# Will this change to a Trainium2 kernel pass its check?

The kernel runs 3 model parts in a row (pe, gru, lumina) on the 8 cores of one Trainium2 chip. It is written with Tile and Bass and kept as a source tree under src/, which a build step joins into one file. The check builds it, runs it in the instruction-level simulator with the race detector on, and compares the outputs with a reference. The source before the change passes.

## The change

~~~diff
--- a/src/common/vectors.py
+++ b/src/common/vectors.py
@@ -33,7 +33,7 @@
     flat = ap[:, :].flatten() if len(ap.shape) == 2 else ap[:]
     return flat.rearrange("(r p) -> r p", p=P)
 def load_early(k, batch):
-    sb, ins, engine = k.sb, k.ins, k.nc.scalar
+    sb, ins, engine = k.sb, k.ins, k.nc.gpsimd
     batch.load(engine, sb.v_ga[:, :], ins["pe_g_a"][:].rearrange("(p c) -> p c", c=8))
     batch.load(engine, sb.v_ba[:, :], ins["pe_b_a"][:].rearrange("(p c) -> p c", c=8))
     for i, name in enumerate(("pe_b_q", "pe_b_k", "pe_b_v")):
--- a/src/pe/attention.py
+++ b/src/pe/attention.py
@@ -5,7 +5,7 @@
 BANKS_MAX, BANKS_SCORE, BANKS_OUT, BANKS_EARLY = banks.of("max")[::2], banks.of("score"), banks.of("out"), banks.of("tile")
 JOBS = [(j, h) for j in range(len(CHUNKS)) for h in range(2)]
 LEAD = 1
-EARLY = 2
+EARLY = 1
 LATER = (1, 3)
 class State:
     def __init__(self, k):
@@ -89,9 +89,9 @@
     maxes = s.maxes
     units = [unit for job in JOBS for unit in units_of(job)]
     later = {}
-    for _ in range(5):
+    for call in p.beside:
         maxes.pop(0)()
-    p.rest()
+        call()
     for _ in range(LEAD):
         maxes.pop(0)()
     for i in range(len(units) + 2 + LATER[-1]):
@@ -101,7 +101,7 @@
             maxes.pop(0)()
         if 2 <= i < len(units) + 2:
             job, t, tiles = units[i - 2]
-            k.pe.after(k.dve, p.values[2] if t + tiles > 8 else None)
+            k.pe.after(k.dve, p.values[min((t + tiles - 1) // 4, 2)])
             value(k, s, job, t, tiles)
             if t + tiles == TILES:
                 later[i + LATER[0]] = lambda job=job: invert(k, s, job)
--- a/src/pe/first.py
+++ b/src/pe/first.py
@@ -1,12 +1,14 @@
-from src.common import banks, rope, tables
+from src.common import banks, rope
+from src.common.warm import warm
 from src.pe import attention, norm, project
 from src.pe.config import CHUNKS, TILES, by_block
 IDLE = {0: 10, 1: 3, 2: 3, 3: 3}
-def blank(k):
-    nc, sb = k.nc, k.sb
-    k.pool.chain(nc.gpsimd.memset(sb.pe_va[:, :, 64:192], 1.0))
-    k.pool.chain(nc.gpsimd.memset(sb.pe_qa[64:128, :, :], 0.0))
-    return k.pool.chain(nc.gpsimd.memset(sb.pe_ka[64:128, :, :], 1.0))
+def blank(k, i):
+    sb, j, h = k.sb, i // 2 % 2, i % 2
+    cols = slice(640 * j, 640 * j + 640)
+    part, value = ((sb.pe_qa[64:128, h, cols], 0.0), (sb.pe_ka[64:128, h, cols], 1.0), (sb.pe_va[:, 5 * h : 5 * h + 5, 64:192], 1.0))[i // 4]
+    k.pool.after(k.pool, k.pool.n)
+    return k.pool.chain(k.nc.gpsimd.memset(part, value))
 class First:
     def __init__(self, k, loads):
         self.k, self.loads, self.n, self.p = k, loads, norm.Norm(), project.Chunks()
@@ -15,6 +17,7 @@
         for t in tiles:
             norm.stats(self.k, self.n, t, self.loads.x[t])
             norm.rows(self.k, self.n, t)
+            self.p.blank = blank(self.k, t)
     def scale(self, t):
         norm.scale(self.k, self.n, t)
     def turn(self, t):
@@ -27,8 +30,8 @@
         self.k.pe.after(self.k.dve, self.scaled)
     def product(self, i, which):
         project.product(self.k, self.p, i, CHUNKS[i], which)
-    def value_product(self, i):
-        self.marks[i] = project.value_product(self.k, self.p, i, CHUNKS[i])
+    def value_product(self, i, *tiles):
+        self.marks[i] = project.value_product(self.k, self.p, i, CHUNKS[i], tiles)
     def values(self, i):
         project.values(self.k, self.p, i, CHUNKS[i], self.marks[i], self.bias)
     def spread(self, i):
@@ -41,8 +44,6 @@
         project.turn(self.k, self.p, i, CHUNKS[i], self.tables[i], which, line or self.k.act, bank)
 def run(k, loads):
     f = First(k, loads)
-    f.p.blank = blank(k)
-    tables.use(k, tables.GATES)
     loads.consts.done(k.pe)
     f.stats(0, 1)
     for t in range(3):
@@ -56,6 +57,7 @@
     f.fold()
     f.spread(0)
     f.turn(4)
+    warm(k, project.BANK_SPARE, 5)
     f.scale(5)
     f.stats(6)
     f.ready(0)
@@ -70,41 +72,39 @@
     f.stats(8)
     f.scale(7)
     f.turn(7)
-    f.value_product(0)
+    f.value_product(0, 0, 1, 2, 3)
     f.table(1)
     f.stats(9)
     f.spread(2)
     f.scale(8)
     f.turn(8)
+    f.scale(9)
+    f.rotate(0, 1)
     f.ready(1)
     f.product(1, 1)
-    f.scale(9)
     f.turn(9)
-    f.rotate(0, 1)
     f.rotate(0, 0, line=k.dve)
+    f.product(1, 0)
     f.values(0)
-    f.product(1, 0)
     f.table(2)
     f.rotate(1, 1)
     s = attention.begin(k, f.p, f.n)
     s.early(k, 2)
     f.ready(2)
     f.product(2, 1)
-    s.early(k, 2)
+    f.rotate(1, 0)
+    s.early(k, 1)
+    f.product(2, 0)
     f.rotate(2, 1)
-    f.product(2, 0)
-    s.early(k, 2)
-    f.value_product(1)
-    s.early(k, 2)
-    f.rotate(1, 0)
-    f.values(1)
-    f.value_product(2)
+    s.early(k, 1)
     p = f.p
-    k.norms, p.last, p.angles = f.n, f.marks[2], f.tables[2]
-    def rest():
+    k.norms, p.tables = f.n, f.tables[2]
+    def last():
         k.pe.after(k.act, k.act.n)
         f.rotate(2, 0, project.BANK_SPARE)
+        f.values(1)
+        f.value_product(2, 0, 1)
         f.values(2)
-    p.rest = rest
+    p.beside = (lambda: None, lambda: f.value_product(1, 0, 1), lambda: f.value_product(1, 2, 3), lambda: None, last)
     return p, s
 
--- a/src/pe/layer.py
+++ b/src/pe/layer.py
@@ -17,7 +17,8 @@
     loads = Loads(k)
     load.x_tiles(k, loads.x)
     consts.load(k, loads.consts)
-    load.projection_weights(k, loads.qkv, loads.x[0])
+    tables.use(k, tables.GATES)
+    load.projection_weights(k, loads.qkv)
     vectors.load_early(k, loads.early)
     load.angles(k, loads.angles)
     vectors.load_late(k, loads.late)
@@ -29,7 +30,7 @@
     for key, out, in_ in (*load.output_weights(k), *load.up_weights(k), *load.down_weights(k)[:4]):
         k.stream.push(key, out, in_)
     projected, s = first.run(k, loads)
-    k.pe.after(k.act, projected.angles)
+    k.pe.after(k.act, projected.tables)
     k.cols = vectors.turn(k, loads.late, project.BANK_SPARE)
     silu = mod.condition(k, (k.pool, k.cols))
     attention.run(k, projected, s)
--- a/src/pe/load.py
+++ b/src/pe/load.py
@@ -13,8 +13,7 @@
     mine = x[bass.ds(k.pid, 1)]
     batch.load(nc.sync, sb.pe_xo[:, 0], mine[0:1, 0:8].squeeze(0))
     batch.load(nc.sync, sb.pe_xo[0:32, 1], mine[0:1, 8:10].squeeze(0))
-def projection_weights(k, batch, first):
-    first.done(k.act)
+def projection_weights(k, batch):
     for i, name in enumerate(("pe_w_q", "pe_w_k", "pe_w_v")):
         batch.load(k.nc.scalar, k.sb.w_qkv[:, i], k.ins[name][:, :].rearrange("(p k) n -> p k n", k=8))
 def output_weights(k):
--- a/src/pe/project.py
+++ b/src/pe/project.py
@@ -40,12 +40,12 @@
     before = s.turns.get((i - 2, which))
     k.act.after(k.dve, before.raw if before else None)
     s.raw[i, which] = k.act.mark(nc.scalar.activation(out=sb.pe_qb[:, i % 2, which, 0:n], in_=ps, func=ACT.Identity, bias=sb.v_cqk[:, which : which + 1], scale=1.0))
-def value_product(k, s, i, chunk):
+def value_product(k, s, i, chunk, tiles):
     nc, sb = k.nc, k.sb
     _, _, t0, n, _, _ = chunk
     ps = sb.bank(BANK_V)[:, 0:n]
     k.pe.after(k.dve, s.values.get(i - 1))
-    for t in range(n // P):
+    for t in tiles:
         for c in range(KC):
             at = t0 + t * P
             inst = nc.tensor.matmul(ps[:, t * P : (t + 1) * P], lhsT=sb.pe_hT[:, c, at : at + P], rhs=sb.w_qkv[:, 2, c], start=(c == 0), stop=(c == KC - 1))
~~~

## Review

The diff rewrites the schedule of src/pe/first.py: blank is split into parts, value_product takes tiles, and warm is called on project.BANK_SPARE. This look reads lines 1-80 of the old file. In which order do the products, turns, values and the blank run now, and which marks does each use?

~~~text
$ cat -n src/pe/first.py | sed -n '1,80p'
1	from src.common import banks, rope, tables
2	from src.pe import attention, norm, project
3	from src.pe.config import CHUNKS, TILES, by_block
4	IDLE = {0: 10, 1: 3, 2: 3, 3: 3}
5	def blank(k):
6	    nc, sb = k.nc, k.sb
7	    k.pool.chain(nc.gpsimd.memset(sb.pe_va[:, :, 64:192], 1.0))
8	    k.pool.chain(nc.gpsimd.memset(sb.pe_qa[64:128, :, :], 0.0))
9	    return k.pool.chain(nc.gpsimd.memset(sb.pe_ka[64:128, :, :], 1.0))
10	class First:
11	    def __init__(self, k, loads):
12	        self.k, self.loads, self.n, self.p = k, loads, norm.Norm(), project.Chunks()
13	        self.angles, self.marks, self.tables = rope.Tables(k.sb.pe_angx, project.BANK_SPARE), {}, {}
14	    def stats(self, *tiles):
15	        for t in tiles:
16	            norm.stats(self.k, self.n, t, self.loads.x[t])
17	            norm.rows(self.k, self.n, t)
18	    def scale(self, t):
19	        norm.scale(self.k, self.n, t)
20	    def turn(self, t):
21	        norm.turn(self.k, self.n, t, banks.of("tile"), project.BANK_SPARE, IDLE.get(t, 0))
22	    def fold(self):
23	        self.scaled, self.bias = project.fold(self.k, self.loads.qkv, self.loads.early)
24	    def ready(self, i):
25	        self.k.pe.after(self.k.act, self.bias)
26	        self.k.pe.after(self.k.act, self.n.copied[min(4 * i + 3, TILES - 1)])
27	        self.k.pe.after(self.k.dve, self.scaled)
28	    def product(self, i, which):
29	        project.product(self.k, self.p, i, CHUNKS[i], which)
30	    def value_product(self, i):
31	        self.marks[i] = project.value_product(self.k, self.p, i, CHUNKS[i])
32	    def values(self, i):
33	        project.values(self.k, self.p, i, CHUNKS[i], self.marks[i], self.bias)
34	    def spread(self, i):
35	        sb, c = self.k.sb, CHUNKS[i]
36	        self.loads.angles.done(self.k.pool)
37	        self.make = self.angles.spread(self.k, [(sb.pe_angn[:, a, c[0] : c[0] + c[1]], by_block(out, c)) for a, out in enumerate((sb.pe_cosT, sb.pe_sinT))])
38	    def table(self, i):
39	        self.tables[i] = self.make()
40	    def rotate(self, i, which, bank=None, line=None):
41	        project.turn(self.k, self.p, i, CHUNKS[i], self.tables[i], which, line or self.k.act, bank)
42	def run(k, loads):
43	    f = First(k, loads)
44	    f.p.blank = blank(k)
45	    tables.use(k, tables.GATES)
46	    loads.consts.done(k.pe)
47	    f.stats(0, 1)
48	    for t in range(3):
49	        f.scale(t)
50	        f.turn(t)
51	        f.stats(t + 2)
52	    f.scale(3)
53	    f.turn(3)
54	    f.stats(5)
55	    f.scale(4)
56	    f.fold()
57	    f.spread(0)
58	    f.turn(4)
59	    f.scale(5)
60	    f.stats(6)
61	    f.ready(0)
62	    f.product(0, 1)
63	    f.turn(5)
64	    f.table(0)
65	    f.product(0, 0)
66	    f.stats(7)
67	    f.spread(1)
68	    f.scale(6)
69	    f.turn(6)
70	    f.stats(8)
71	    f.scale(7)
72	    f.turn(7)
73	    f.value_product(0)
74	    f.table(1)
75	    f.stats(9)
76	    f.spread(2)
77	    f.scale(8)
78	    f.turn(8)
79	    f.ready(1)
80	    f.product(1, 1)
~~~

Lines 44-80 show blank emitted once before the first stats, and value_product(0) emitted once for a chunk; ready waits for bias, copied and scaled (lines 24-27), while the waits inside the products, turns and values stay open. project.py decides those of the products and values, so from the diff hunk this look reads it. What do product, value_product, values and turn wait on, and in which banks do they write?

~~~text
$ cat -n src/pe/project.py | sed -n '1,80p'
1	from src.common import banks, rope
2	from src.common.names import ACT, ALU, P
3	from src.pe.config import KC
4	BANK_Q, BANK_K, BANKS_TURN, BANK_V, BANK_SPARE = (banks.of(n) for n in ("q", "k", "pair", "v", "spare"))
5	def fold(k, weights, early):
6	    nc, sb = k.nc, k.sb
7	    weights.done(k.pe)
8	    early.done(k.pe)
9	    ps, pv = sb.bank(BANK_Q), sb.bank(BANK_K)[:, 0:P]
10	    for i in range(2):
11	        for c in range(KC):
12	            nc.tensor.matmul(ps[:, i : i + 1], lhsT=sb.w_qkv[:, i, c], rhs=sb.v_ba[:, c : c + 1], start=(c == 0), stop=False)
13	        inst = nc.tensor.matmul(ps[:, i : i + 1], lhsT=sb.v_bqkv[:, i], rhs=sb.k_ones[0:1, 0:1], start=False, stop=True)
14	    qk = k.pe.mark(inst)
15	    for c in range(KC):
16	        nc.tensor.matmul(pv, lhsT=sb.v_ba[:, c : c + 1].broadcast_to([P, P]), rhs=sb.w_qkv[:, 2, c], start=(c == 0), stop=False)
17	    v = k.pe.mark(nc.tensor.matmul(pv, lhsT=sb.k_ones[0:1, :], rhs=sb.v_bqkv[:, 2], start=False, stop=True))
18	    early.done(k.dve)
19	    gains = k.dve.mark(nc.vector.tensor_copy(sb.v_gaf[:, :], sb.v_ga[:, :]))
20	    k.dve.after(k.pe, qk)
21	    nc.vector.tensor_copy(sb.v_cqk[:, :], ps[:, 0:2])
22	    k.act.after(k.pe, v)
23	    bias = k.act.mark(nc.scalar.copy(sb.pe_cvb[:, :], pv))
24	    k.dve.after(k.pe, v)
25	    k.dve.after(k.dve, gains)
26	    for c in range(KC):
27	        inst = nc.vector.tensor_scalar_mul(sb.w_qkv[:, :, c], sb.w_qkv[:, :, c], sb.v_gaf[:, c : c + 1])
28	    return k.dve.mark(inst), bias
29	class Chunks:
30	    def __init__(self):
31	        self.raw, self.turns, self.values = {}, {}, {}
32	def product(k, s, i, chunk, which):
33	    nc, sb = k.nc, k.sb
34	    _, _, t0, n, _, _ = chunk
35	    ps = sb.bank((BANK_Q, BANK_K)[which])[:, 0:n]
36	    k.pe.after(k.act, s.raw.get((i - 1, which)))
37	    for c in range(KC):
38	        inst = nc.tensor.matmul(ps, lhsT=sb.w_qkv[:, which, c], rhs=sb.pe_hT[:, c, t0 : t0 + n], start=(c == 0), stop=(c == KC - 1))
39	    k.act.after(k.pe, k.pe.mark(inst))
40	    before = s.turns.get((i - 2, which))
41	    k.act.after(k.dve, before.raw if before else None)
42	    s.raw[i, which] = k.act.mark(nc.scalar.activation(out=sb.pe_qb[:, i % 2, which, 0:n], in_=ps, func=ACT.Identity, bias=sb.v_cqk[:, which : which + 1], scale=1.0))
43	def value_product(k, s, i, chunk):
44	    nc, sb = k.nc, k.sb
45	    _, _, t0, n, _, _ = chunk
46	    ps = sb.bank(BANK_V)[:, 0:n]
47	    k.pe.after(k.dve, s.values.get(i - 1))
48	    for t in range(n // P):
49	        for c in range(KC):
50	            at = t0 + t * P
51	            inst = nc.tensor.matmul(ps[:, t * P : (t + 1) * P], lhsT=sb.pe_hT[:, c, at : at + P], rhs=sb.w_qkv[:, 2, c], start=(c == 0), stop=(c == KC - 1))
52	    return k.pe.mark(inst)
53	def turn(k, s, i, chunk, tables, which, line, bank=None):
54	    sb = k.sb
55	    _, _, t0, n, _, _ = chunk
56	    cols, dst = slice(t0, t0 + n), (sb.pe_qa, sb.pe_ka)[which]
57	    k.dve.after(k.act, tables)
58	    before, t1, t2 = s.turns.get((i - 1, which)), sb.pe_t1[:, which, 0:n], sb.pe_t2[:, which, 0:n]
59	    mark = rope.products(k, sb.pe_qb[:, i % 2, which, 0:n], (k.act, s.raw[i, which]), sb.pe_cosT[:, cols], sb.pe_sinT[:, cols], t1, t2, before.turned if before else None)
60	    if before:
61	        before.hold(k.pe)
62	    outs = [(slice(0, 64), dst[0:64, 0, cols], line), (slice(64, 128), dst[0:64, 1, cols], line)]
63	    s.turns[i, which] = rope.add(k, mark, BANKS_TURN[which] if bank is None else bank, n, t1, t2, outs)
64	def values(k, s, i, chunk, mark, bias):
65	    nc, sb = k.nc, k.sb
66	    _, _, t0, n, _, _ = chunk
67	    ps = sb.bank(BANK_V)[:, 0:n].rearrange("p (t f) -> p t f", f=P)
68	    a, tiles = t0 // P, n // P
69	    k.dve.after(k.pe, mark)
70	    k.dve.after(k.act, bias)
71	    for h, at in ((0, 0), (1, 192)):
72	        add = sb.pe_cvb[:, 64 * h : 64 * h + 64].unsqueeze(1).broadcast_to([P, tiles, 64])
73	        inst = nc.vector.tensor_tensor(out=sb.pe_va[:, a : a + tiles, at : at + 64], in0=ps[:, :, 64 * h : 64 * h + 64], in1=add, op=ALU.add)
74	    s.values[i] = k.dve.mark(inst)
~~~

project.py shows value_product waits the DVE mark of values(i - 1), products wait the act mark of the chunk before, and fold writes BANK_Q and BANK_K. The attention hunk changes EARLY, p.rest and the values wait, so attention.py follows. What does early() use, how many maxes are popped, and where do the scores wait for turns, blank and values?

~~~text
$ cat -n src/pe/attention.py | sed -n '1,80p'
1	from src.common import banks, softmax, tables
2	from src.common.names import AXIS, P
3	from src.pe.config import CHUNKS, SCALE, TILES
4	PIECES = ((0, 512), (512, 768))
5	BANKS_MAX, BANKS_SCORE, BANKS_OUT, BANKS_EARLY = banks.of("max")[::2], banks.of("score"), banks.of("out"), banks.of("tile")
6	JOBS = [(j, h) for j in range(len(CHUNKS)) for h in range(2)]
7	LEAD = 1
8	EARLY = 2
9	LATER = (1, 3)
10	class State:
11	    def __init__(self, k):
12	        self.max_ring, self.score_ring = softmax.Pass(BANKS_MAX), softmax.Pass(BANKS_SCORE)
13	        self.early_ring = softmax.Pass(BANKS_EARLY)
14	        self.rows, self.scored, self.weighed, self.inverse, self.divided = {}, {}, {}, {}, {}
15	        self.first, self.maxes = [], []
16	        for i, job in enumerate(JOBS):
17	            first, second, finish = max_units(k, self, job, self.early_ring if i < EARLY else self.max_ring)
18	            (self.first if i < EARLY else self.maxes).extend(first)
19	            self.maxes += [*second, finish]
20	    def early(self, k, count):
21	        for _ in range(count):
22	            self.first.pop(0)()
23	def max_units(k, s, job, ring):
24	    sb, nc = k.sb, k.nc
25	    j, h = job
26	    _, _, t0, n, _, _ = CHUNKS[j]
27	    tiles = n // P
28	    def unit(t, i):
29	        k0, width = PIECES[i]
30	        softmax.max_unit(k, (ring, s.max_ring)[i], sb.pe_qa[:, h, t0 + t * P : t0 + (t + 1) * P], sb.pe_ka[:, h], k0, width, sb.pe_m2[:, h, t, i : i + 1])
31	    def finish():
32	        m = sb.pe_m1[:, h, 0:tiles]
33	        k.dve.after(*s.max_ring.read[s.max_ring.count - 1])
34	        mark = k.dve.mark(nc.vector.reduce_max(out=m, in_=sb.pe_m2[:, h, 0:tiles], axis=AXIS.X))
35	        s.rows[job] = softmax.max_rows(k, m, mark, tiles, s.max_ring, sb.pe_qa[64:65, h, t0 : t0 + n], k.dve)
36	    return [lambda t=t: unit(t, 0) for t in range(tiles)], [lambda t=t: unit(t, 1) for t in range(tiles)], finish
37	def units_of(job):
38	    tiles = 512 // CHUNKS[job[0]][3]
39	    return [(job, t, tiles) for t in range(0, TILES, tiles)]
40	def score(k, s, job, t, tiles):
41	    sb, (j, h) = k.sb, job
42	    _, _, t0, n, _, _ = CHUNKS[j]
43	    probs = (sb.pe_PT0, sb.pe_PT1)[h]
44	    if t == 0:
45	        k.pe.after(k.dve, s.rows[job])
46	    free = (k.pe, s.weighed.get((j - 1, h, t + tiles - 1)))
47	    keys = [sb.pe_ka[:, h, u * P : (u + 1) * P] for u in range(t, t + tiles)]
48	    s.scored[job, t] = softmax.score_unit(k, s.score_ring, sb.pe_qa[:, h, t0 : t0 + n], keys, n, SCALE, probs[:, t : t + tiles, 0:n], free)
49	def value(k, s, job, t, tiles):
50	    sb, (j, h) = k.sb, job
51	    n = CHUNKS[j][3]
52	    probs = (sb.pe_PT0, sb.pe_PT1)[h]
53	    if t == 0:
54	        k.pe.after(k.dve, s.divided.get((j - 1, h)))
55	    for u in range(t, t + tiles):
56	        s.weighed[j, h, u] = softmax.value_unit(k, sb.bank(BANKS_OUT[h])[:, 0:n], sb.pe_va[:, u, h * P : h * P + P], probs[:, u, 0:n], s.scored[job, t], u == 0, u == TILES - 1)
57	def invert(k, s, job):
58	    sb, (j, h) = k.sb, job
59	    n = CHUNKS[j][3]
60	    mine, sums = softmax.halves(h == 1)
61	    k.act.after(k.pe, s.weighed[j, h, TILES - 1])
62	    k.act.after(k.dve, s.divided.get((j - 1, h)))
63	    k.act.chain(softmax.log(k, sb.pe_ln[mine, 0:n], sb.bank(BANKS_OUT[h])[sums, 0:n]))
64	    s.inverse[job] = k.act.mark(softmax.inverse(k, sb.pe_rl[mine, 0:n], sb.pe_ln[mine, 0:n]))
65	def divide(k, s, job):
66	    sb, (j, h) = k.sb, job
67	    _, _, _, n, each, own = CHUNKS[j]
68	    mine = softmax.halves(h == 1)[0]
69	    src = sb.bank(BANKS_OUT[h])[mine, 0:n].rearrange("p (c w) -> p c w", w=each)
70	    rec = sb.pe_rl[mine, 0:n].rearrange("p (c w) -> p c w", w=each)
71	    k.dve.after(k.act, s.inverse[job])
72	    s.divided[job] = k.dve.mark(k.nc.vector.tensor_mul(sb.pe_mix[mine, :, own : own + each], src, rec))
73	    if h == 1:
74	        k.pool.after(k.dve, s.divided[job])
75	        k.x.scatter(f"mix{j}", sb.pe_mixall[:, :, own : own + each], sb.pe_mix[:, :, own : own + each])
76	def begin(k, p, n):
77	    for which in range(2):
78	        p.turns[0, which].hold(k.pe)
79	    k.pe.after(k.pool, p.blank)
80	    k.pe.after(k.act, n.copied[TILES - 1])
~~~

attention.py lines 4 and 28 to 36 show that unit(t, 0) reads keys up to column 512 of pe_ka and unit(t, 1) the following 768; finish writes row 64 of pe_qa, after the max ring. begin waits turns[0], p.blank and copied[9]. Lines after 80 are missing. What does run wait on before its maxes, and what does it issue after the five units?

~~~text
$ cat -n src/pe/attention.py | sed -n '76,125p'
76	def begin(k, p, n):
77	    for which in range(2):
78	        p.turns[0, which].hold(k.pe)
79	    k.pe.after(k.pool, p.blank)
80	    k.pe.after(k.act, n.copied[TILES - 1])
81	    return State(k)
82	def run(k, p, s):
83	    for i in (1, 2):
84	        p.turns[i, 1].hold(k.pe)
85	    for which in range(2):
86	        k.pe.after(k.act, p.raw[2, which])
87	    k.pe.after(*s.early_ring.read[s.early_ring.count - 1])
88	    tables.use(k, tables.ATTENTION)
89	    maxes = s.maxes
90	    units = [unit for job in JOBS for unit in units_of(job)]
91	    later = {}
92	    for _ in range(5):
93	        maxes.pop(0)()
94	    p.rest()
95	    for _ in range(LEAD):
96	        maxes.pop(0)()
97	    for i in range(len(units) + 2 + LATER[-1]):
98	        if i < len(units):
99	            score(k, s, *units[i])
100	        if maxes:
101	            maxes.pop(0)()
102	        if 2 <= i < len(units) + 2:
103	            job, t, tiles = units[i - 2]
104	            k.pe.after(k.dve, p.values[2] if t + tiles > 8 else None)
105	            value(k, s, job, t, tiles)
106	            if t + tiles == TILES:
107	                later[i + LATER[0]] = lambda job=job: invert(k, s, job)
108	                later[i + LATER[1]] = lambda job=job: divide(k, s, job)
109	        if i in later:
110	            later[i]()
111	    return s
~~~

attention.py lines 92-104 run five maxes and then p.rest(); the value wait was values[2] only when t + tiles > 8. Hazards so far: BANK_V or BANK_SPARE shared with the max, score or tile banks; lost readers of p.last and p.angles; the blank timing. This grep asks: which banks carry which names, and who uses them or those attributes?

~~~text
$ grep -rnE 'banks\.of|^BANKS? *=|"(spare|tile|pair|max)"|\.last\b|\.angles\b|\.beside|def warm|warm\(|def of\(|\.x\[|tables\.use|w_qkv|load_early|pe_xo|BANK_SPARE, *[0-9]' src
src/pe/first.py:13:        self.angles, self.marks, self.tables = rope.Tables(k.sb.pe_angx, project.BANK_SPARE), {}, {}
src/pe/first.py:16:            norm.stats(self.k, self.n, t, self.loads.x[t])
src/pe/first.py:21:        norm.turn(self.k, self.n, t, banks.of("tile"), project.BANK_SPARE, IDLE.get(t, 0))
src/pe/first.py:36:        self.loads.angles.done(self.k.pool)
src/pe/first.py:37:        self.make = self.angles.spread(self.k, [(sb.pe_angn[:, a, c[0] : c[0] + c[1]], by_block(out, c)) for a, out in enumerate((sb.pe_cosT, sb.pe_sinT))])
src/pe/first.py:45:    tables.use(k, tables.GATES)
src/pe/first.py:103:    k.norms, p.last, p.angles = f.n, f.marks[2], f.tables[2]
src/pe/norm.py:33:    warm(k, spare, idle)
src/pe/output.py:4:BANKS, BANKS_OWN, BANKS_NORM = banks.of("wo"), banks.of("own"), banks.of("norm")
src/pe/output.py:13:            nc.tensor.transpose(ps[:, i, 0:P], sb.pe_xo[:, 0, c * P : (c + 1) * P], sb.k_ident[:, :])
src/pe/output.py:14:            inst = nc.tensor.transpose(ps[:, i, P:OWN], sb.pe_xo[0:32, 1, c * P : (c + 1) * P], sb.k_ident[0:32, 0:32])
src/pe/layer.py:14:        self.angles, self.own = Batch(tc, "angles"), Batch(tc, "own")
src/pe/layer.py:20:    load.projection_weights(k, loads.qkv, loads.x[0])
src/pe/layer.py:21:    vectors.load_early(k, loads.early)
src/pe/layer.py:22:    load.angles(k, loads.angles)
src/pe/layer.py:28:    loads.x[TILES - 1].done(k.sp)
src/pe/layer.py:32:    k.pe.after(k.act, projected.angles)
src/pe/layer.py:41:    warm(k, attention.BANKS_SCORE[1], 12)
src/pe/layer.py:52:            warm(k, banks.of("warm_wo"), 4)
src/pe/layer.py:55:            warm(k, banks.of("warm_wo"), 4)
src/pe/layer.py:57:    tables.use(k, tables.GELU)
src/pe/layer.py:59:    tables.use(k, tables.GATES)
src/pe/mlp.py:6:BANKS, BANKS_DOWN, BANKS_ROWS = banks.of("up"), banks.of("down"), banks.of("rows0")
src/pe/project.py:4:BANK_Q, BANK_K, BANKS_TURN, BANK_V, BANK_SPARE = (banks.of(n) for n in ("q", "k", "pair", "v", "spare"))
src/pe/project.py:12:            nc.tensor.matmul(ps[:, i : i + 1], lhsT=sb.w_qkv[:, i, c], rhs=sb.v_ba[:, c : c + 1], start=(c == 0), stop=False)
src/pe/project.py:16:        nc.tensor.matmul(pv, lhsT=sb.v_ba[:, c : c + 1].broadcast_to([P, P]), rhs=sb.w_qkv[:, 2, c], start=(c == 0), stop=False)
src/pe/project.py:27:        inst = nc.vector.tensor_scalar_mul(sb.w_qkv[:, :, c], sb.w_qkv[:, :, c], sb.v_gaf[:, c : c + 1])
src/pe/project.py:38:        inst = nc.tensor.matmul(ps, lhsT=sb.w_qkv[:, which, c], rhs=sb.pe_hT[:, c, t0 : t0 + n], start=(c == 0), stop=(c == KC - 1))
src/pe/project.py:51:            inst = nc.tensor.matmul(ps[:, t * P : (t + 1) * P], lhsT=sb.pe_hT[:, c, at : at + P], rhs=sb.w_qkv[:, 2, c], start=(c == 0), stop=(c == KC - 1))
src/pe/plan.py:6:    ("w_qkv", W_QKV, (P, 3, 8, P), BF, "start", "qkv"),
src/pe/plan.py:34:    ("pe_xo", A0 + 44544, (P, 2, 1024), BF, "att", "att"),
src/pe/attention.py:5:BANKS_MAX, BANKS_SCORE, BANKS_OUT, BANKS_EARLY = banks.of("max")[::2], banks.of("score"), banks.of("out"), banks.of("tile")
src/pe/attention.py:88:    tables.use(k, tables.ATTENTION)
src/pe/load.py:14:    batch.load(nc.sync, sb.pe_xo[:, 0], mine[0:1, 0:8].squeeze(0))
src/pe/load.py:15:    batch.load(nc.sync, sb.pe_xo[0:32, 1], mine[0:1, 8:10].squeeze(0))
src/pe/load.py:19:        batch.load(k.nc.scalar, k.sb.w_qkv[:, i], k.ins[name][:, :].rearrange("(p k) n -> p k n", k=8))
src/gru/layer.py:22:        self.last = mark
src/gru/layer.py:24:    g, late = entry.g, output.Output(k, 2, 1, banks.of("late"))
src/gru/layer.py:27:        warm(k, banks.of("warm_gru"), 2)
src/gru/layer.py:32:    steps.run(k, g, entry.last, {0: start, 4: beside((angles, fold.shift)), 5: seed}, fills)
(75 lines in all)
~~~

The grep gave 40 of 75 lines: w_qkv sits at W_QKV in src/pe/plan.py with lifetime start to qkv, and layer.py lines 20 and 32 use the changed calls; the bank numbers behind the names were not listed. From the layer.py hunk: what waits for the qkv lifetime to end, and which marks does the code after first.run use?

~~~text
$ cat -n src/pe/layer.py | sed -n '1,66p'
1	from src.common import banks, consts, tables, vectors
2	from src.common.lines import Batch
3	from src.common.warm import warm
4	from src.gru import layer as gru_layer
5	from src.lumina import layer as lumina_layer
6	from src.lumina import load as lumina_load
7	from src.lumina import mod
8	from src.pe import attention, first, load, mlp, output, project
9	from src.pe.config import TILES
10	class Loads:
11	    def __init__(self, k):
12	        tc = k.tc
13	        self.early, self.late, self.consts, self.qkv = (Batch(tc, n) for n in ("early", "late", "consts", "qkv"))
14	        self.angles, self.own = Batch(tc, "angles"), Batch(tc, "own")
15	        self.x = [Batch(tc, f"x{t}") for t in range(TILES)]
16	def start(k):
17	    loads = Loads(k)
18	    load.x_tiles(k, loads.x)
19	    consts.load(k, loads.consts)
20	    load.projection_weights(k, loads.qkv, loads.x[0])
21	    vectors.load_early(k, loads.early)
22	    load.angles(k, loads.angles)
23	    vectors.load_late(k, loads.late)
24	    return loads
25	def run(k):
26	    nc, sb = k.nc, k.sb
27	    loads = start(k)
28	    loads.x[TILES - 1].done(k.sp)
29	    for key, out, in_ in (*load.output_weights(k), *load.up_weights(k), *load.down_weights(k)[:4]):
30	        k.stream.push(key, out, in_)
31	    projected, s = first.run(k, loads)
32	    k.pe.after(k.act, projected.angles)
33	    k.cols = vectors.turn(k, loads.late, project.BANK_SPARE)
34	    silu = mod.condition(k, (k.pool, k.cols))
35	    attention.run(k, projected, s)
36	    k.sp.after(k.pe, projected.turns[2, 0].turned)
37	    k.sp.after(k.dve, projected.turns[2, 0].raw)
38	    load.own_rows(k, loads.own)
39	    for key, out, in_ in (*load.down_weights(k)[4:], *lumina_load.mod_weights(k)[:1]):
40	        k.stream.push(key, out, in_)
41	    warm(k, attention.BANKS_SCORE[1], 12)
42	    mod_loads = lumina_load.mod_weights(k)
43	    k.x.arrived(k.sp, "mix2")
44	    for (key, out, in_), free in zip(mod_loads[1:3], ((k.pe, s.weighed[2, 1, 9]), (k.dve, s.divided[2, 1]))):
45	        k.stream.push(key, out, in_, [free])
46	    x_mark = output.own_transposed(k, loads.own, (s.max_ring.read[s.max_ring.count - 1],) * 2)
47	    k.stream.push(*mod_loads[3], [(k.dve, x_mark)])
48	    def idle(i):
49	        if i == 0:
50	            k.pe.after(k.dve, s.divided[2, 1])
51	            mod.columns(k, silu, (6, 7))
52	            warm(k, banks.of("warm_wo"), 4)
53	        else:
54	            k.mod = mod.columns(k, silu, (0, 1, 2, 3, 4, 5, 8))
55	            warm(k, banks.of("warm_wo"), 4)
56	    h2 = output.run(k, x_mark, s, idle)
57	    tables.use(k, tables.GELU)
58	    act, x2_mark = mlp.up(k, h2, (mod.BANK, mod.send(k, k.mod, h2)))
59	    tables.use(k, tables.GATES)
60	    for line in (k.act, k.dve):
61	        k.x.departed(line, k.x.sent)
62	    gru_layer.prefetch(k, lumina_load.projection_weights(k))
63	    lumina_layer.prefetch_early(k)
64	    k.gains = mod.gains(k)
65	    entry = gru_layer.Entry(k, gru_layer.small_loads(k, [(k.pe, k.wo_done)]))
66	    angles = lumina_layer.Angles(k)
~~~

layer.py 36-40: SP waits turns[2, 0].turned and .raw, then loads own rows, down weights and the first mod weight; no wait on value_product(2), which in the diff is now emitted after rotate(2, 0). p.last is absent from it. The w_qkv line of the grep leads to src/pe/plan.py: which tiles overlap w_qkv, pe_xo, pe_qa, pe_ka and pe_va?

~~~text
$ cat -n src/pe/plan.py | sed -n '1,60p'
1	from src.common.names import BF, F32, P
2	W_QKV, W_O, W_UP, W_DN, A0 = 4096, 10240, 26624, 92160, 157696
3	X_TILES = W_DN + 45056
4	DN_HEAD = 16
5	ROWS = (
6	    ("w_qkv", W_QKV, (P, 3, 8, P), BF, "start", "qkv"),
7	    ("w_o", W_O, (P, 8, 1024), BF, "start", "wo"),
8	    ("w_up", W_UP, (P, 8, 8, 512), BF, "start", "up"),
9	    ("w_dn", W_DN, (P, DN_HEAD, 1024), BF, "start", "down"),
10	    ("w_dn_tail", W_DN + DN_HEAD * 2048, (P, 32 - DN_HEAD, 1024), BF, "att", "down"),
11	    ("pe_x", X_TILES, (P, 10, 1024), BF, "start", "qkv"),
12	    ("pe_hT", A0, (P, 8, 1280), BF, "start", "qkv"),
13	    ("pe_hn", W_DN + 32768, (P, 4, 1024), BF, "start", "qkv"),
14	    ("pe_qb", A0 + 20736, (P, 2, 2, 512), BF, "start", "qkv"),
15	    ("pe_t1", A0 + 26624, (P, 2, 512), BF, "start", "qkv"),
16	    ("pe_t2", W_DN + 40960, (P, 2, 512), BF, "start", "qkv"),
17	    ("pe_cvb", A0 + 28672, (P, P), F32, "start", "qkv"),
18	    ("pe_qa", A0 + 29184, (P, 2, 1280), BF, "start", "att"),
19	    ("pe_ka", A0 + 34304, (P, 2, 1280), BF, "start", "att"),
20	    ("pe_va", A0 + 39424, (P, 10, 256), BF, "start", "att"),
21	    ("pe_cosT", A0 + 44544, (P, 1280), BF, "start", "qkv"),
22	    ("pe_sinT", A0 + 47104, (P, 1280), BF, "start", "qkv"),
23	    ("pe_mixall", A0 + 49664, (P, 8, 160), BF, "start", "wo"),
24	    ("v_bqkv", A0 + 53504, (1, 3, P), BF, "start", "qkv"),
25	    ("pe_angn", A0 + 52224, (P, 2, 10, 32), BF, "start", "qkv"),
26	    ("pe_angx", W_DN + 43008, (P, 8, 2, 32, 2), BF, "start", "qkv"),
27	    ("pe_PT0", A0, (P, 10, 512), BF, "att", "att"),
28	    ("pe_PT1", A0 + 10240, (P, 10, 512), BF, "att", "att"),
29	    ("pe_m2", A0 + 20480, (P, 2, 4, 2), F32, "att", "att"),
30	    ("pe_m1", A0 + 20608, (P, 2, 4), BF, "att", "att"),
31	    ("pe_ln", A0 + 20672, (P, 512), F32, "att", "att"),
32	    ("pe_rl", A0 + 22720, (P, 512), F32, "att", "att"),
33	    ("pe_mix", A0 + 24768, (P, 8, 160), BF, "att", "wo"),
34	    ("pe_xo", A0 + 44544, (P, 2, 1024), BF, "att", "att"),
35	    ("pe_xT", A0 + 52224, (P, 8, 160), BF, "att", "wo"),
36	    ("pe_x2", A0, (P, 8, 160), F32, "wo", "down"),
37	    ("pe_x2b", A0 + 5120, (P, 8, 160), BF, "wo", "wo"),
38	    ("pe_c", A0 + 7680, (P, 8, 160), F32, "wo", "wo"),
39	    ("pe_sq", A0 + 12800, (P, 8, 160), BF, "wo", "wo"),
40	    ("pe_h2", A0 + 15360, (P, 8, 160), BF, "wo", "up"),
41	    ("pe_rstd", A0 + 17920, (P, 2, 160), F32, "wo", "wo"),
42	    ("pe_hid", A0 + 29184, (P, 32, 160), BF, "up", "down"),
43	    ("pe_y0", A0 + 19200, (P, 8, 160), BF, "down", "l_att"),
44	    ("pe_y0n", A0 + 21760, (P, 2, 1024), BF, "down", "l_qkv"),
45	)
~~~

plan.py line 6 places w_qkv at 4096 with 3 * 8 * 128 bf16 values, 6144 bytes, so to 10240, for lifetime start to qkv; PT0 and PT1 lie over pe_hT. The mod_weights of layer.py come from the lumina folder, whose plan must give their addresses. Which lumina tile lies in 4096 to 10240, and for which lifetime?

~~~text
$ cat -n src/lumina/plan.py | sed -n '1,45p'
1	from src.common.names import BF, F32, P
2	from src.pe.plan import A0, W_DN
3	W0 = 68608
4	V0 = 4096
5	L0, L1 = A0, A0 + 29184 + 18048
6	ROWS = (
7	    ("l_w_qkv", W0, (P, 12, 576), BF, "down", "l_qkv"),
8	    ("l_w_o", W0 + 13824, (P, 2, 1536), BF, "down", "l_wo"),
9	    ("l_w_mod0", A0 + 29184, (P, 12, 640), BF, "wo", "wo"),
10	    ("l_w_mod3", A0 + 44544, (P, 12, 128), BF, "wo", "wo"),
11	    ("l_w_mod1", 4096, (P, 12, 256), BF, "att", "wo"),
12	    ("l_w_mod2", A0 + 20736, (P, 12, 128), BF, "wo", "wo"),
13	    ("l_w_gate", W0 + 47616, (P, 12, 512), BF, "gru", "l_ff"),
14	    ("l_w_up", W0 + 59904, (P, 12, 512), BF, "gru", "l_ff"),
15	    ("l_w_down", W0 + 72192, (P, 4, 1536), BF, "gru", "l_down"),
16	    ("l_silu", 3264, (P, 12), BF, "start", "wo"),
17	    ("l_modown", 3296, (P, 9), F32, "start", "gru"),
18	    ("l_mod", 3360, (P, 8, 9), F32, "start", "end"),
19	    ("l_g1", 3648, (P, 12), F32, "start", "end"),
20	    ("l_g2", 3712, (P, 12), F32, "start", "end"),
21	    ("l_th", 3776, (P, 12), F32, "start", "gru"),
22	    ("l_c0", 3872, (P, 12), F32, "start", "gru"),
23	    ("l_nT", L0 + 1536, (P, 6, 32), BF, "l_in", "l_in"),
24	    ("l_cx", L0 + 1920, (P, 6, 32), F32, "l_in", "l_in"),
25	    ("l_sqx", L0 + 2688, (P, 6, 32), BF, "l_in", "l_in"),
26	    ("l_rx", L0 + 3072, (P, 2, 32), F32, "l_in", "l_in"),
27	    ("l_nall", L0 + 7680, (P, 8, 6, 32), BF, "up", "l_qkv"),
28	    ("l_sh", 3936, (P, 12), BF, "start", "end"),
29	    ("l_brow", W0 + 22272, (P, 576), BF, "gru", "l_qkv"),
30	    ("l_f0", L0 + 5120, (P, 576), F32, "gru", "l_in"),
31	    ("l_f1", L0 + 10752, (P, 576), F32, "gru", "l_in"),
32	    ("l_f2", L0 + 13056, (P, 576), F32, "gru", "l_in"),
33	    ("l_f3", L0 + 15360, (P, 576), F32, "gru", "l_in"),
34	    ("l_f4", L0 + 52480, (P, 576), F32, "gru", "l_in"),
35	    ("l_f5", W0 + 19968, (P, 576), F32, "gru", "l_in"),
36	    ("l_xT", L1, (P, 6, 32), BF, "l_in", "l_wo"),
37	    ("l_angx", W0 + 84480, (P, 8, 2, 32, 2), BF, "gru", "l_in"),
38	    ("l_angn", L0 + 7424, (P, 2, 2, 32), BF, "up", "l_in"),
39	    ("l_cosT", W0 + 86784, (P, 256), BF, "gru", "l_qkv"),
40	    ("l_sinT", W0 + 87296, (P, 256), BF, "gru", "l_qkv"),
41	    ("l_recv", V0, (P, 8, 384), BF, "l_in", "l_down"),
42	    ("l_h2all", V0 + 6144, (P, 8, 12, 32), BF, "l_in", "l_ff"),
43	    ("l_sq", V0 + 18432, (P, 3, 256), BF, "l_qkv", "l_qkv"),
44	    ("l_rs", V0 + 19968, (P, 3, 256), F32, "l_qkv", "l_qkv"),
45	    ("l_ln", V0 + 23040, (P, 3, 256), F32, "l_qkv", "l_qkv"),
~~~

lumina/plan.py line 11 places l_w_mod1 at 4096 with 12 * 256 bf16 values, 6144 bytes, thus exactly over w_qkv. layer.py line 39 pushes the first of mod_weights. From there: is l_w_mod1 that first weight, and which engine, waits and marks do push, turned and hold in the helpers set?

~~~text
$ grep -rnE 'l_w_mod1|def mod_weights|def push|k\.stream *=|class Stream|turned|def hold|def down_weights|l_w_mod[0-9].*ins|self\.sp *=' src
src/main.py:17:        self.pool, self.sp = Line(tc, nc.gpsimd, "pool"), Line(tc, nc.sync, "sp")
src/pe/norm.py:7:        self.stats, self.roots, self.rows, self.turned, self.copied = {}, {}, {}, {}, {}
src/pe/norm.py:26:    k.dve.after(k.pe, s.turned.get(t - 4))
src/pe/norm.py:38:    s.turned[t] = k.pe.mark(inst)
src/pe/norm.py:41:    k.act.after(k.pe, s.turned[t])
src/pe/layer.py:36:    k.sp.after(k.pe, projected.turns[2, 0].turned)
src/pe/mlp.py:59:        self.turned = k.pe.mark(inst)
src/pe/mlp.py:62:        k.act.after(k.pe, self.turned)
src/pe/project.py:59:    mark = rope.products(k, sb.pe_qb[:, i % 2, which, 0:n], (k.act, s.raw[i, which]), sb.pe_cosT[:, cols], sb.pe_sinT[:, cols], t1, t2, before.turned if before else None)
src/pe/load.py:26:def down_weights(k):
src/gru/state.py:14:def keep_turned(k, g, s, marks):
src/gru/state.py:30:    keep_turned(k, g, 0, turn_part(k, k.sb.g_hb, k.sb.k_ident, 0, True, True))
src/gru/state.py:40:    keep_turned(k, g, s, marks)
src/common/stream.py:2:class Stream:
src/common/stream.py:4:        self.sp = sp
src/common/stream.py:8:    def push(self, key, out, in_, free=(), most=LANES):
src/common/rope.py:4:        self.wide, self.bank, self.turned, self.copied = wide, bank, 0, 0
src/common/rope.py:9:        k.pool.after(k.pe, self.turned)
src/common/rope.py:25:        self.turned = k.pe.mark(inst)
src/common/rope.py:26:        k.act.after(k.pe, self.turned)
src/common/rope.py:32:    def __init__(self, raw, turned, read):
src/common/rope.py:33:        self.raw, self.turned, self.read = raw, turned, read
src/common/rope.py:34:    def hold(self, line):
src/common/rope.py:47:    turned = k.pe.mark(nc.tensor.matmul(ps, lhsT=sb.k_turn[:, :], rhs=t2, start=False, stop=True))
src/common/rope.py:50:        line.after(k.pe, turned)
src/common/rope.py:52:    return Turn(mark, turned, read)
src/lumina/plan.py:11:    ("l_w_mod1", 4096, (P, 12, 256), BF, "att", "wo"),
src/lumina/mod.py:19:    w, key, at = {5: (sb.l_w_mod2, "l_mod2", 0), 6: (sb.l_w_mod1, "l_mod0", 0), 7: (sb.l_w_mod1, "l_mod0", 1), 8: (sb.l_w_mod3, "l_mod3", 0)}.get(
src/lumina/fold.py:46:    def seed(self, out, at, n, turned):
src/lumina/fold.py:49:        rows, by = sb.l_brow[:, at : at + n], sb.k_32th[:, :].broadcast_to([P, out.shape[1] if turned else P])
src/lumina/fold.py:50:        lhs, rhs = (rows, by) if turned else (by, rows)
src/lumina/load.py:11:def mod_weights(k):
src/lumina/load.py:13:    parts = ((sb.l_w_mod1, 768, 256), (sb.l_w_mod0, 0, 640), (sb.l_w_mod2, 640, 128), (sb.l_w_mod3, 1024, 128))
~~~

lumina/load.py line 13 names l_w_mod1 first of mod_weights, so it is the one layer.py line 39 pushes; rope.py line 47 makes turned the PE mark of the k_turn matmul alone. stream.py, where push begins, decides the rest. Does push with empty free add any wait of SP on PE before the transfer starts?

~~~text
$ cat -n src/common/stream.py | sed -n '1,45p'
1	LANES = 6
2	class Stream:
3	    def __init__(self, tc, sp):
4	        self.sp = sp
5	        self.sems = [tc.alloc_semaphore(f"stream_{i}") for i in range(LANES)]
6	        self.count = 0
7	        self.at = {}
8	    def push(self, key, out, in_, free=(), most=LANES):
9	        i, lane = self.count, self.count % LANES
10	        if i >= most:
11	            self.arrived(self.sp, i - most)
12	        for line, mark in free:
13	            self.sp.after(line, mark)
14	        self.sp.e.dma_start(out=out, in_=in_).then_inc(self.sems[lane], 16)
15	        self.at[key] = i
16	        self.count += 1
17	    def pieces(self, key, parts, free=(), most=LANES):
18	        for i, (out, in_) in enumerate(parts):
19	            self.push((key, i), out, in_, free, most)
20	        self.at[key] = self.count - 1, len(parts)
21	    def wait(self, line, key):
22	        last, count = self.at[key] if isinstance(self.at[key], tuple) else (self.at[key], 1)
23	        for i in range(max(last - count + 1, last - LANES + 1), last + 1):
24	            self.arrived(line, i)
25	    def arrived(self, line, i):
26	        lane, value = i % LANES, 16 * (i // LANES + 1)
27	        name = f"stream_{lane}"
28	        if line.seen.get(name, 0) < value:
29	            line.e.wait_ge(self.sems[lane], value)
30	            line.seen[name] = value
~~~

rope.py line 47 is a PE mark on one matmul, and layer.py line 36 waits on it through k.sp.after; k.sp is a Line (src/main.py:17), and src/common/lines.py, from which layer.py line 2 imports Batch, is read next. Does after wait for exactly the marked count of that engine, or could it take in matmuls issued later, such as those of value_product(2)?

~~~text
$ cat -n src/common/lines.py | sed -n '1,75p'
1	class Line:
2	    def __init__(self, tc, engine, name):
3	        self.e, self.name = engine, name
4	        self.sem = tc.alloc_semaphore(f"line_{name}")
5	        self.n = 0
6	        self.seen = {}
7	    def mark(self, inst):
8	        inst.then_inc(self.sem, 1)
9	        self.n += 1
10	        return self.n
11	    def chain(self, inst):
12	        value = self.mark(inst)
13	        self.after(self, value)
14	        return value
15	    def after(self, line, value):
16	        if value and self.seen.get(line.name, 0) < value:
17	            self.e.wait_ge(line.sem, value)
18	            self.seen[line.name] = value
19	class Batch:
20	    def __init__(self, tc, name):
21	        self.name, self.sem, self.n = name, tc.alloc_semaphore(f"batch_{name}"), 0
22	    def load(self, engine, out, in_):
23	        engine.dma_start(out=out, in_=in_).then_inc(self.sem, 16)
24	        self.n += 16
25	        return self
26	    def done(self, line):
27	        if line.seen.get(self.name, 0) < self.n:
28	            line.e.wait_ge(self.sem, self.n)
29	            line.seen[self.name] = self.n
~~~

push adds waits only on stream semaphores and the free list, empty at layer.py line 39, and after waits exactly the given mark; so turned does not include later matmuls. The bank names v, spare, tile, max and score remain open; project.py line 1 imports them from src/common/banks.py. Do value_product and the max ring, now interleaved, share a bank?

~~~text
$ cat -n src/common/banks.py | sed -n '1,60p'
1	from src.common.stages import STAGES
2	ROWS = (
3	    ("tile", (0, 1), "start", "qkv", ()),
4	    ("q", (2,), "start", "qkv", ()),
5	    ("k", (3,), "start", "qkv", ()),
6	    ("pair", (4, 5), "start", "qkv", ()),
7	    ("v", (6,), "start", "qkv", ()),
8	    ("spare", (7,), "start", "qkv", ()),
9	    ("max", (0, 1, 2, 3), "qkv", "att", ("tile", "q", "k")),
10	    ("score", (4, 5), "att", "att", ()),
11	    ("out", (6, 7), "att", "att", ()),
12	    ("own", (2, 3), "wo", "wo", ()),
13	    ("wo", (0, 1, 2, 3), "wo", "wo", ("own",)),
14	    ("norm", (4, 5), "wo", "wo", ()),
15	    ("mod", (7,), "wo", "up", ()),
16	    ("warm_wo", (6,), "wo", "wo", ()),
17	    ("up", (0, 1, 2, 3, 6, 7, 4, 5), "up", "up", ("mod",)),
18	    ("down", (0, 1, 2, 3), "down", "down", ()),
19	    ("rows0", (4, 7), "gru_out", "gru_out", ()),
20	    ("gate_rx", (0, 1), "gru", "gru", ()),
21	    ("gate_z", (2, 3), "gru", "gru", ()),
22	    ("gate_h", (4,), "gru", "gru", ()),
23	    ("state", (5, 6), "down", "gru", ()),
24	    ("warm_gru", (7,), "gru", "gru", ()),
25	    ("shift", (7, 3), "gru", "gru", ("gate_z", "warm_gru")),
26	    ("angles", (1,), "gru", "gru", ("gate_rx",)),
27	    ("late", (1, 3), "gru", "gru_out", ("gate_rx", "gate_z", "shift", "angles")),
28	    ("norm_x", (0, 2), "gru_out", "l_in", ()),
29	    ("rows1_late", (5,), "gru_out", "l_in", ()),
30	    ("warm_in", (3,), "l_in", "l_in", ()),
31	    ("pack", (0, 1, 2), "l_qkv", "l_qkv", ()),
32	    ("mean", (3, 4, 5), "l_qkv", "l_qkv", ()),
33	    ("l_v", (6, 7), "l_qkv", "l_qkv", ()),
34	    ("l_score", (0, 1, 2), "l_att", "l_att", ()),
35	    ("l_max", (3, 4, 5), "l_att", "l_att", ()),
36	    ("l_out", (3, 4, 5), "l_att", "l_att", ("l_max",)),
37	    ("l_row", (6, 7), "l_att", "l_att", ()),
38	    ("warm_att", (7,), "l_att", "l_att", ("l_row",)),
39	    ("early", (7,), "l_att", "l_att", ("l_row", "warm_att")),
40	    ("part", (0, 1, 2, 6), "l_wo", "l_wo", ()),
41	    ("sum", (7, 0), "l_wo", "l_wo", ("part",)),
42	    ("rows1_early", (2,), "l_wo", "l_wo", ("part",)),
43	    ("l_norm", (3, 4), "l_wo", "l_wo", ()),
44	    ("warm_wo2", (5,), "l_wo", "l_wo", ()),
45	    ("gate", (0, 2), "l_ff", "l_ff", ()),
46	    ("gated", (1, 6), "l_ff", "l_ff", ()),
47	    ("part2", (3, 4, 5, 7), "l_down", "l_down", ()),
48	    ("sum2", (0, 6), "l_down", "l_down", ()),
49	    ("rows2", (1, 2), "l_down", "l_down", ()),
50	)
51	def checked(rows):
52	    stage, table = STAGES.index, {}
53	    for i, (name, banks, first, last, _) in enumerate(rows):
54	        for other, others, a, b, _ in rows[:i]:
55	            meet = stage(first) <= stage(b) and stage(a) <= stage(last) and set(banks) & set(others)
56	            assert not meet or other in rows[i][4], (other, name)
57	        table[name] = banks
58	    return table
59	TABLE = checked(ROWS)
60	def of(name):
~~~

banks.py puts v at bank 6, max at 0 to 3 and out at 6 and 7, so value_product and the max ring share no bank. v and out share bank 6; the max-ring waits that may order them were not read, so this stays open. The weight overlap at 4096 is decided. Does the check report a data race on w_qkv and l_w_mod1?

## Verdict

1. The diff moves value_product(2) from before attention.run into last(), after rotate(2, 0), and drops p.last.
2. w_qkv occupies 4096 to 10240 (pe/plan.py:6). l_w_mod1 starts at 4096 with 12 * 256 * 2 = 6144 bytes (lumina/plan.py:11), the same range. lumina/load.py:13 puts it first in mod_weights, and layer.py:39 pushes it on SP.
3. Before that push, SP waits turns[2, 0].turned and .raw (layer.py:36-37). turned is the PE mark of one matmul (rope.py:47). In the old order value_product(2) preceded that mark on PE, so its reads of w_qkv[:, 2] were covered.
4. Now those matmuls (project.py:51) follow the mark, after waiting DVE values[1]. Line.after waits exactly the given count (lines.py:15-18). push adds only stream-lane waits and an empty free list (stream.py:8-14). The write of l_w_mod1 and the reads of w_qkv[:, 2] are therefore unordered: this risk weighs most and fires.
5. v is bank 6, max is 0 to 3 (banks.py:7-9): no shared bank. For value waits, min((t + tiles - 1) // 4, 2) selects the chunk of each unit: closed. out shares bank 6 with v; the ring waits were not read, so this is open, likely covered.
6. The blank split and the spare-bank warm were not read through in norm.py and warm.py; both are open and likely safe.

Forecast: data race.

## The check

~~~text
tile_stack_pe_gru_lumina.py: 47 modules, 2041 lines
E   concourse.bass_interp.WorkerRaceCondition: Worker process crashed during simulation: 1 (exit code 1), 2 (exit code 1), 3 (exit code 1), 4 (exit code 1), 5 (exit code 1), 6 (exit code 1), 7 (exit code 1), 8 (exit code 1)
E   Worker 1 raised bass_rust.RaceCondition: Single-core race (core 0)
E   WRITE(timed_kernel/l_w_mod1_179) without proper synchronization with prior op READ(timed_kernel/w_qkv_117) which is PE instruction #301, but this WRITE is only synchronized with PE instructions through #292. The current op is SDMA packets on HWDGE queue of SP (qSPDynamicHW) engines 0,1,2,3,4,5,6,7,8,9,10,11,12,13,14,15 (#47 on engine 0).
E   Prior Instruction I-950 :  PE Matmult out=[dt.float32@psum_banks_set+3200:[[4096, 128], [1, 128]]] in=[dt.bfloat16@timed_kernel/w_qkv_117_set+2048:[[3072, 128], [1, 128]], dt.bfloat16@timed_kernel/pe_hT_123_set+1152:[[10240, 128], [1, 128]]] start_tensor_calc=True stop_tensor_calc=False tile_size=(128, 128) tile_position=(0, 0)  layer=timed_kernel
E   Current Instruction I-1471 :  SP DMACopy wait:S[stream_0]>=48 out=[dt.bfloat16@timed_kernel/l_w_mod1_179_set:[[3072, 128], [256, 12], [1, 256]]] in=[dt.bfloat16@lumina_w_mod_set+768:[[1152, 128], [147456, 12], [1, 256]]] queue=qSPDynamicHW mode=Copy oob_is_err=True cce_op=AluOpType.bypass single_packet=False ant_dge_precooked=True  update:S[stream_0]+=16 layer=timed_kernel
E   Prior READ AP: PhysicalAccessPattern(ap=[[3072, 128], [1, 128]], offset=2048, dtype=dt.bfloat16, dynamic_ap_info=None, memref='timed_kernel/w_qkv_117', memsetref='timed_kernel/w_qkv_117_set', shape_register=None, bass_ap=None)
E   Current WRITE AP: PhysicalAccessPattern(ap=[[3072, 128], [256, 12], [1, 256]], offset=0, dtype=dt.bfloat16, dynamic_ap_info=None, memref='timed_kernel/l_w_mod1_179', memsetref='timed_kernel/l_w_mod1_179_set', shape_register=None, bass_ap=None)
E   Shadow view of prior READ:167
E   Shadow view of current WRITE:631
E   Prior Instruction Traceback:
E     File "test_sim_stack_pe_gru_lumina.py", line 1161, in test_tile_stack_pe_gru_lumina
E       _rtest()
E     File "test_sim_stack_pe_gru_lumina.py", line 867, in test_tile_stack_pe_gru_lumina
E       _ret = tile_stack_pe_gru_lumina_kernel(tc, ins, outs)
E     File "src/main.py:36, in tile_stack_pe_gru_lumina_kernel
E       schedule__run(k)
E     File "src/schedule.py:15, in schedule__run
E       schedule__stages(k)
E     File "src/schedule.py:20, in schedule__stages
E       y, entry, angles = pe_layer__run(k)
E     File "src/pe/layer.py:36, in pe_layer__run
E       pe_attention__run(k, projected, s)
E     File "src/pe/attention.py:94, in pe_attention__run
E       call()
E     File "src/pe/first.py:106, in last
E       f.value_product(2, 0, 1)
E     File "src/pe/first.py:34, in value_product
E       self.marks[i] = pe_project__value_product(self.k, self.p, i, pe_config__CHUNKS[i], tiles)
E     File "src/pe/project.py:51, in pe_project__value_product
E       inst = nc.tensor.matmul(ps[:, t * common_names__P : (t + 1) * common_names__P], lhsT=sb.pe_hT[:, c, at : at + common_names__P], rhs=sb.w_qkv[:, 2, c], start=(c == 0), stop=(c == pe_config__KC - 1))
E   Current Instruction Traceback:
E     File "test_sim_stack_pe_gru_lumina.py", line 1161, in test_tile_stack_pe_gru_lumina
E       _rtest()
E     File "test_sim_stack_pe_gru_lumina.py", line 867, in test_tile_stack_pe_gru_lumina
E       _ret = tile_stack_pe_gru_lumina_kernel(tc, ins, outs)
E     File "src/main.py:36, in tile_stack_pe_gru_lumina_kernel
E       schedule__run(k)
E     File "src/schedule.py:15, in schedule__run
E       schedule__stages(k)
E     File "src/schedule.py:20, in schedule__stages
...
E     File "src/common/stream.py:14, in push
E       self.sp.e.dma_start(out=out, in_=in_).then_inc(self.sems[lane], 16)
E   caused by RuntimeError: in instruction I-1471: OpDebugInfo(OpDebugInfoData { op_name: None, tensorizer_id: None, filename: Some("tile_stack_pe_gru_lumina.py"), lineno: Some(119), bass_funcname: Some("common_stream__Stream.push"), kernel_name: Some("test_tile_stack_pe_gru_lumina:timed_kernel"), 
E   (The other workers' errors are in this exception's `raised`, and on stderr.)
1 failed
~~~

## Finding the cause

The check names the race: an SP DMA into l_w_mod1 is ordered with PE only through #292, while PE #301, a value_product(2) matmul at first.py:106, reads w_qkv. An SP wait on a later PE mark would order the two. In the changed first.py, where does last() hold the mark of value_product(2), and is it reachable from layer.py?

~~~text
$ cat -n src/pe/first.py | sed -n '44,110p'
44	        project.turn(self.k, self.p, i, CHUNKS[i], self.tables[i], which, line or self.k.act, bank)
45	def run(k, loads):
46	    f = First(k, loads)
47	    loads.consts.done(k.pe)
48	    f.stats(0, 1)
49	    for t in range(3):
50	        f.scale(t)
51	        f.turn(t)
52	        f.stats(t + 2)
53	    f.scale(3)
54	    f.turn(3)
55	    f.stats(5)
56	    f.scale(4)
57	    f.fold()
58	    f.spread(0)
59	    f.turn(4)
60	    warm(k, project.BANK_SPARE, 5)
61	    f.scale(5)
62	    f.stats(6)
63	    f.ready(0)
64	    f.product(0, 1)
65	    f.turn(5)
66	    f.table(0)
67	    f.product(0, 0)
68	    f.stats(7)
69	    f.spread(1)
70	    f.scale(6)
71	    f.turn(6)
72	    f.stats(8)
73	    f.scale(7)
74	    f.turn(7)
75	    f.value_product(0, 0, 1, 2, 3)
76	    f.table(1)
77	    f.stats(9)
78	    f.spread(2)
79	    f.scale(8)
80	    f.turn(8)
81	    f.scale(9)
82	    f.rotate(0, 1)
83	    f.ready(1)
84	    f.product(1, 1)
85	    f.turn(9)
86	    f.rotate(0, 0, line=k.dve)
87	    f.product(1, 0)
88	    f.values(0)
89	    f.table(2)
90	    f.rotate(1, 1)
91	    s = attention.begin(k, f.p, f.n)
92	    s.early(k, 2)
93	    f.ready(2)
94	    f.product(2, 1)
95	    f.rotate(1, 0)
96	    s.early(k, 1)
97	    f.product(2, 0)
98	    f.rotate(2, 1)
99	    s.early(k, 1)
100	    p = f.p
101	    k.norms, p.tables = f.n, f.tables[2]
102	    def last():
103	        k.pe.after(k.act, k.act.n)
104	        f.rotate(2, 0, project.BANK_SPARE)
105	        f.values(1)
106	        f.value_product(2, 0, 1)
107	        f.values(2)
108	    p.beside = (lambda: None, lambda: f.value_product(1, 0, 1), lambda: f.value_product(1, 2, 3), lambda: None, last)
109	    return p, s
~~~

Lines 44-110 of first.py were asked for the mark of value_product(2); it is kept in f.marks[2] when the diff is followed. Before the patch, the changed blank and warm calls need their waits. norm.py holds stats and turn with the spare bank. Which waits guard the spare bank and the tile banks there?

~~~text
$ cat -n src/pe/norm.py | sed -n '1,50p'
1	from src.common import consts
2	from src.common.warm import warm
3	from src.common.names import ALU
4	from src.pe.config import CHUNKS, EPS, KC
5	class Norm:
6	    def __init__(self):
7	        self.stats, self.roots, self.rows, self.turned, self.copied = {}, {}, {}, {}, {}
8	def stats(k, s, t, x_batch):
9	    nc, sb, slot = k.nc, k.sb, t % 3
10	    x = sb.pe_x[:, t]
11	    x_batch.done(k.dve)
12	    nc.vector.bn_stats(sb.v_st[:, slot, 0], x[:, 0:512])
13	    m = k.dve.mark(nc.vector.bn_stats(sb.v_st[:, slot, 1], x[:, 512:1024]))
14	    k.dve.after(k.dve, m)
15	    s.stats[t] = k.dve.mark(nc.vector.bn_aggr(sb.v_mv[:, slot], sb.v_st[:, slot].rearrange("p a b -> p (a b)")))
16	def rows(k, s, t):
17	    nc, sb, slot = k.nc, k.sb, t % 3
18	    rs = sb.v_rs[:, slot : slot + 1]
19	    k.pool.after(k.dve, s.stats[t])
20	    k.pool.chain(nc.gpsimd.tensor_scalar_add(rs, sb.v_mv[:, slot, 1:2], EPS))
21	    s.roots[t] = k.pool.mark(consts.inverse_root(k, rs, 1))
22	def scale(k, s, t):
23	    nc, sb, slot = k.nc, k.sb, t % 3
24	    k.dve.after(k.pool, s.roots[t])
25	    k.dve.after(k.dve, s.stats[t])
26	    k.dve.after(k.pe, s.turned.get(t - 4))
27	    s.rows[t] = k.dve.mark(
28	        nc.vector.tensor_scalar(out=sb.pe_hn[:, t % 4], in0=sb.pe_x[:, t], scalar1=sb.v_mv[:, slot, 0:1], scalar2=sb.v_rs[:, slot : slot + 1], op0=ALU.subtract, op1=ALU.mult)
29	    )
30	def turn(k, s, t, banks, spare, idle):
31	    nc, sb, bank = k.nc, k.sb, banks[t % 2]
32	    ps = sb.bank_bf(bank).rearrange("p (k t) -> p k t", k=KC)
33	    warm(k, spare, idle)
34	    k.pe.after(k.dve, s.rows[t])
35	    k.pe.after(k.act, s.copied.get(t - 2))
36	    for c in range(KC):
37	        inst = nc.tensor.transpose(ps[:, c], sb.pe_hn[:, t % 4, c:1024:KC], sb.k_ident[:, :])
38	    s.turned[t] = k.pe.mark(inst)
39	    first, blocks, at, n, _, _ = CHUNKS[min(t // 4, 2)]
40	    dst = sb.pe_hT[:, :, at : at + n].rearrange("p k (c i b) -> p k i c b", c=8, i=blocks)[:, :, t - first]
41	    k.act.after(k.pe, s.turned[t])
42	    s.copied[t] = k.act.mark(nc.scalar.copy(dst, ps.rearrange("p k (c b) -> p k c b", b=16)))
~~~

norm.py and first.py lines 44-109 show no second reader of the spare bank before table(0), and f.marks[2] is set at first.py line 106 but not exported to layer.py. Bank 6, read by values(2) and written by value, is still open. How do Pass and max_unit in the softmax code order PE after the reads of DVE?

~~~text
$ grep -rnE 'class|def |after|mark|read|count|bank' src/common/softmax.py
2:class Pass:
3:    def __init__(self, banks):
4:        self.banks, self.count, self.written, self.read = banks, 0, {}, {}
5:    def take(self, k):
6:        u = self.count
7:        self.count += 1
8:        if u >= len(self.banks):
9:            k.pe.after(*self.read[u - len(self.banks)])
10:        return u, self.banks[u % len(self.banks)]
11:def max_unit(k, ring, q, keys, k0, n, out):
13:    u, bank = ring.take(k)
14:    ps = k.sb.bank(bank, -(-n // 512))
18:    ring.written[u] = k.pe.mark(inst)
19:    k.dve.after(k.pe, ring.written[u])
20:    ring.read[u] = (k.dve, k.dve.mark(nc.vector.reduce_max(out=out, in_=ps[:, 0:n], axis=AXIS.X)))
21:def max_rows(k, m, mark, count, ring, q_row, copier):
23:    u, bank = ring.take(k)
24:    ps = k.sb.bank(bank)[64:65, 0 : count * P]
25:    k.pe.after(k.dve, mark)
26:    for i in range(count):
28:    ring.written[u] = k.pe.mark(inst)
29:    copier.after(k.pe, ring.written[u])
31:    ring.read[u] = (copier, copier.mark(copy(q_row, ps)))
32:    return ring.read[u][1]
33:def score_unit(k, ring, q, keys, n, scale, probs, probs_free):
35:    u, bank = ring.take(k)
36:    ps = k.sb.bank(bank)[:, 0 : len(keys) * n].rearrange("p (t n) -> p t n", n=n)
39:    ring.written[u] = k.pe.mark(inst)
40:    k.act.after(k.pe, ring.written[u])
41:    k.act.after(*probs_free)
42:    ring.read[u] = (k.act, k.act.mark(nc.scalar.activation(out=probs, in_=ps, func=ACT.Exp, scale=scale)))
43:    return ring.read[u][1]
44:def value_unit(k, out, values, probs, probs_mark, first, last):
45:    k.pe.after(k.act, probs_mark)
46:    return k.pe.mark(k.nc.tensor.matmul(out, lhsT=values, rhs=probs, start=first, stop=last))
47:def halves(odd):
49:def log(k, out, sums):
51:def inverse(k, out, logs):
~~~

softmax.py lines 5-10 and 20 show that a max unit waits the DVE read two units earlier; the first value follows four units after last(), so values(2) has left bank 6: closed. Remaining is the race on w_qkv. Does an SP wait on the PE mark of value_product(2), kept as p.last, cure it?

The message names a WRITE to l_w_mod1 by an SP DMA, ordered with PE only through #292, against the READ of w_qkv by PE matmul #301 (project.py:51, called from first.py:106). l_w_mod1 and w_qkv both start at byte 4096 (pe/plan.py:6, lumina/plan.py:11). In layer.py SP waits turns[2, 0].turned before the push (lines 36 and 39-40 of the listing before the change). The old source issued value_product(2) before rotate(2, 0), so that mark covered its reads. The change calls value_product(2, 0, 1) in last() after rotate(2, 0), so its matmuls follow the mark. Its own PE mark f.marks[2] is later on PE than turned and covers both; SP can wait that one instead.

~~~diff
--- a/src/pe/first.py
+++ b/src/pe/first.py
@@ -104,6 +104,7 @@
         f.rotate(2, 0, project.BANK_SPARE)
         f.values(1)
         f.value_product(2, 0, 1)
+        p.last = f.marks[2]
         f.values(2)
     p.beside = (lambda: None, lambda: f.value_product(1, 0, 1), lambda: f.value_product(1, 2, 3), lambda: None, last)
     return p, s
--- a/src/pe/layer.py
+++ b/src/pe/layer.py
@@ -34,7 +34,7 @@
     k.cols = vectors.turn(k, loads.late, project.BANK_SPARE)
     silu = mod.condition(k, (k.pool, k.cols))
     attention.run(k, projected, s)
-    k.sp.after(k.pe, projected.turns[2, 0].turned)
+    k.sp.after(k.pe, projected.last)
     k.sp.after(k.dve, projected.turns[2, 0].raw)
     load.own_rows(k, loads.own)
     for key, out, in_ in (*load.down_weights(k)[4:], *lumina_load.mod_weights(k)[:1]):
~~~

The race between l_w_mod1 and w_qkv likely disappears, since SP now waits the last PE matmul that reads w_qkv. The kernel likely passes, with the new order of blank, products and maxes kept as the change set it.

~~~text
tile_stack_pe_gru_lumina.py: 47 modules, 2042 lines
Relative error of output 0 in the simulator: 2.944e-03
Relative error of output 1 in the simulator: 4.073e-03
Relative error of output 2 in the simulator: 4.554e-03
1 passed
~~~

The fix was run again with one part left out at a time (lines of the changed kernel):
- src/pe/first.py:107: needed; without it: E   AttributeError: 'pe_project__Chunks' object has no attribute 'last'
- src/pe/layer.py:37: needed; without it: E   concourse.bass_interp.WorkerRaceCondition: Worker process crashed during simulation: 1 (exit code 1), 2 (exit code 1), 3 (exit code 1), 4 (exit code 1), 5 (exit code 1), 6 (exit code 1), 7 (exit c

## Why

In src/pe/plan.py w_qkv lies at byte 4096, where src/lumina/plan.py also puts l_w_mod1, 6144 bytes each. Before loading l_w_mod1, SP in src/pe/layer.py waited the PE mark turns[2, 0].turned. The change moved value_product(2), which reads w_qkv, after rotate(2, 0), which sets that mark. The check reported a RaceCondition: the SP DMA write was synchronized with PE only through #292, while PE #301 read w_qkv. With SP waiting value_product(2)'s own mark instead, kept as p.last, the kernel passed; the run without the layer.py part of the fix raised a WorkerRaceCondition again, though its text as printed names no tensor.

In these runs, the load over w_qkv held where the PE mark that SP waited came at or after the last value_product matmul, and failed where that mark came before it.

Read before the verdict: src/pe/first.py:1-80, src/pe/project.py:1-80, src/pe/attention.py:1-80, src/pe/attention.py:76-125, src/pe/layer.py:1-66, src/pe/plan.py:1-60, src/lumina/plan.py:1-45, src/common/stream.py:1-45, src/common/lines.py:1-75, src/common/banks.py:1-60.
